# Will this change to a Trainium2 kernel pass its check?

The kernel runs 3 model parts in a row (beit, dsv2, gptneo) on the 8 cores of one Trainium2 chip. It is written with Tile and Bass and kept as a source tree under src/, which a build step joins into one file. The check builds it, runs it in the instruction-level simulator with the race detector on, and compares the outputs with a reference. The source before the change passes.

## The change

~~~diff
--- a/src/beit/attention.py
+++ b/src/beit/attention.py
@@ -1,32 +1,34 @@
 from concourse import mybir
+from src.beit.qkv import values
 from src.common.consts import first_column
 from src.common.order import NUMBER
 from src.common.sems import RING
 from src.common.softmax import attend
 ACT = mybir.ActivationFunctionType
-def run(nc, arena, c, t, s, at, values):
+SCORES = (0, 1, 2, 6)
+def run(nc, arena, c, t, s, at):
     bv = first_column("beit_b_v")
+    own = (slice(0, 64), slice(64, 128))
     for n in (NUMBER["beit.hank0"], NUMBER["beit.hank1"]):
         nc.tensor.wait_ge(s.ring[n % RING], 16 * (n // RING + 1))
-    def scores(n):
-        h, i = n // 4, n % 4
-        own, q = slice(h * 64, h * 64 + 64), slice(i * 128, (i + 1) * 128)
-        lo = 384 - 128 * i
-        nc.tensor.matmul(arena.bank(n % 3), c.flip[:], t.hank[:, h, lo:lo + 512], start=True, stop=False)
-        nc.tensor.matmul(arena.bank(n % 3), t.qT[own, q], t.kT[own, :], start=False, stop=True).then_inc(s.pe, 1)
-    def mix(h):
-        own = slice(h * 64, h * 64 + 64)
+    def scores(tiles):
+        for n in tiles:
+            lo = 384 - 128 * (n // 2)
+            nc.tensor.matmul(arena.bank(SCORES[n % 4]), c.flip[:], t.hank[:, n % 2, lo:lo + 512], start=True, stop=False)
+        for n in tiles:
+            q = slice(n // 2 * 128, n // 2 * 128 + 128)
+            nc.tensor.matmul(arena.bank(SCORES[n % 4]), t.qT[own[n % 2], q], t.kT[own[n % 2], :], start=False, stop=True).then_inc(s.pe, 1)
+    def mix(_):
         for r in range(4):
-            mm = nc.tensor.matmul(arena.banks[4 + h][own, :], t.v[:, r, own], t.pt[:, h, r, :], start=r == 0, stop=r == 3)
+            for h in range(2):
+                mm = nc.tensor.matmul(arena.banks[4][own[h], :], t.v[:, r, own[h]], t.pt[:, h, r, :], start=r == 0, stop=r == 3)
         mm.then_inc(s.pe, 1)
-    def leave(h):
-        own = slice(h * 64, h * 64 + 64)
-        nc.scalar.activation(t.mixT[own, :], arena.banks[4 + h][own, :], ACT.Identity,
-                             bias=c.cols_a[own, bv:bv + 1], scale=1.0).then_inc(s.act, 1)
-    nc.tensor.wait_ge(s.dve, at[2])
+    def leave(_):
+        nc.scalar.activation(t.mixT[:], arena.bank(4), ACT.Identity, bias=c.cols_a[:, bv:bv + 1], scale=1.0).then_inc(s.act, 1)
+    nc.tensor.wait_ge(s.dve, at[2] - 1)
     nc.tensor.wait_ge(s.act, at[1])
-    at, left = attend(nc, arena, c, s, at, [512] * 8, scores, t.p, t.small[:, 8:40], (3, 7),
-                      lambda n: t.pt[:, n // 4, :, n % 4 * 128:n % 4 * 128 + 128], (0, 1, 2, 4, 5, 6), {0: (5, (2, 3)), 1: (8, (6, 7))}, mix, leave, 6,
-                      lambda at: values(nc, arena, t, s, at))
+    at, left = attend(nc, arena, c, s, at, [512] * 8, SCORES, 2, scores, t.p, t.small[:, 8:40], (3, 7),
+                      lambda n: t.pt[:, n % 2, :, n // 2 * 128:n // 2 * 128 + 128], (0, 1, 2, 4, 5, 6), {0: (8, (6, 7))}, mix, leave,
+                      None, lambda n, pe, act: values(nc, arena, t, s, n, pe, act))
     return at
 
--- a/src/beit/qkv.py
+++ b/src/beit/qkv.py
@@ -28,16 +28,19 @@
     nc.scalar.wait_ge(s.dve, dve + 1)
     nc.scalar.activation(t.kT[:], arena.bank(5), ACT.Identity, bias=c.cols_a[:, bk:bk + 1], scale=1.0).then_inc(s.act, 1)
     return pe + 4, act + 1, dve + 3, pool
-def values(nc, arena, t, s, at):
-    pe, act, dve, pool = at
-    load = NUMBER["beit.wv"]
-    nc.tensor.wait_ge(s.ring[load % RING], 16 * (load // RING + 1))
-    for r in range(4):
-        for k in range(8):
-            mm = nc.tensor.matmul(arena.bank(7)[:, r * 128:(r + 1) * 128], t.hT[:, k, r * 128:(r + 1) * 128], t.wv[:, k, :],
-                                  start=k == 0, stop=k == 7)
+def values(nc, arena, t, s, r, pe, act):
+    if r == 0:
+        load = NUMBER["beit.wv"]
+        nc.tensor.wait_ge(s.ring[load % RING], 16 * (load // RING + 1))
+    if r > 3:
+        return pe, act
+    for k in range(8):
+        mm = nc.tensor.matmul(arena.bank(5)[:, r * 128:(r + 1) * 128], t.hT[:, k, r * 128:(r + 1) * 128], t.wv[:, k, :],
+                              start=k == 0, stop=k == 7)
+    if r < 3:
+        return pe, act
     mm.then_inc(s.pe, 1)
     nc.scalar.wait_ge(s.pe, pe + 1)
-    nc.scalar.copy(t.v[:, :, :], arena.bank(7).rearrange("p (r e) -> p r e", r=4)).then_inc(s.act, 1)
-    return pe + 1, act + 1, dve, pool
+    nc.scalar.copy(t.v[:, :, :], arena.bank(5).rearrange("p (r e) -> p r e", r=4)).then_inc(s.act, 1)
+    return pe + 1, act + 1
 
--- a/src/beit/stages.py
+++ b/src/beit/stages.py
@@ -38,7 +38,7 @@
         at = norm_in.run(nc, arena, c, t, s)
         done.update({(s.dve, at[2] + 1): [c.cols_a[:]], (s.dve, at[2] + 2): [c.cols_b[:]]})
         at = qkv.run(nc, arena, c, t, s, at)
-        at = mix.run(nc, arena, c, t, s, at, qkv.values)
+        at = mix.run(nc, arena, c, t, s, at)
         settle(done, s, at, [t.x, t.h, t.hT, t.stats, t.aggr, t.small, t.wq, t.wk, t.wv, t.qT, t.kT, t.v, t.p, t.pt, t.mixT, t.hank,
                              t.gb, c.eye, c.flip, c.ones, c.first, c.rows_a, c.rows_b, c.eps6, *arena.banks])
 def gains(k):
--- a/src/common/order.py
+++ b/src/common/order.py
@@ -4,9 +4,9 @@
     "dsv2.wkvr2", "dsv2.wkvr3", "dsv2.lift",
     "dsv2.wo",
     "dsv2.wg0",
-    "dsv2.wu0",
+    "dsv2.wu0", "dsv2.wg1",
     "gptneo.k0", "gptneo.k1",
-    "dsv2.wg1", "dsv2.wu1", "dsv2.sg1", "dsv2.su1", "dsv2.wd0", "dsv2.wd1", "dsv2.wd2", "dsv2.wd3",
+    "dsv2.wu1", "dsv2.sg1", "dsv2.su1", "dsv2.wd0", "dsv2.wd1", "dsv2.wd2", "dsv2.wd3",
     "gptneo.wq", "gptneo.wk", "gptneo.wv", "gptneo.v0", "gptneo.v1", "gptneo.bo", "gptneo.wo",
 )
 NUMBER = {name: n for n, name in enumerate(ORDER)}
--- a/src/common/softmax.py
+++ b/src/common/softmax.py
@@ -3,17 +3,21 @@
 ALU = mybir.AluOpType
 ACT = mybir.ActivationFunctionType
 AX = mybir.AxisListType
-def attend(nc, arena, c, s, at, widths, scores, p, m, turned, dst, on_act, after, mix, leave, idle=None, between=None):
+def attend(nc, arena, c, s, at, widths, ring, group, scores, p, m, turned, dst, on_act, after, mix, leave, idle=None, fill=None):
     pe, act, dve, pool = at
-    count = len(widths)
+    count, ahead = len(widths), len(ring) // group
     of_scores, of_exp, evac, left, due = {}, {}, {}, {}, []
-    for n in range(3):
-        scores(n)
-        pe += 1
-        of_scores[n] = pe
+    def form(g):
+        tiles = range(g * group, min((g + 1) * group, count))
+        scores(tiles)
+        for i, n in enumerate(tiles):
+            of_scores[n] = pe + i + 1
+        return len(tiles)
+    for g in range(ahead):
+        pe += form(g)
     for n in range(-1, count + 1):
         if n + 1 < count:
-            sb, pn, k = arena.bank((n + 1) % 3, widths[n + 1]), p[:, (n + 1) % 3, 0:widths[n + 1]], 4 * n + 4
+            sb, pn, k = arena.bank(ring[(n + 1) % len(ring)], widths[n + 1]), p[:, (n + 1) % 3, 0:widths[n + 1]], 4 * n + 4
             nc.vector.wait_ge(s.pe, of_scores[n + 1])
             nc.vector.tensor_reduce(m[:, k:k + 1], sb, AX.X, ALU.max, negate=True).then_inc(s.dve, 1)
             dve += 1
@@ -21,9 +25,6 @@
             nc.scalar.activation(pn, sb, ACT.Exp, bias=m[:, k:k + 1], scale=1.0, accum_out=m[:, k + 1:k + 2]).then_inc(s.act, 1)
             act += 1
             of_exp[n + 1] = act
-        if n == -1 and between:
-            pe, act, dve, pool = between((pe, act, dve, pool))
-            of_values = act
         if 0 <= n < count:
             pn, k, w = p[:, n % 3, 0:widths[n]], 4 * n, widths[n]
             nc.vector.wait_ge(s.act, of_exp[n])
@@ -34,18 +35,16 @@
             nc.tensor.wait_ge(s.dve, dve)
             if n >= 2:
                 nc.tensor.wait_ge(*evac[n - 2])
-            elif between:
-                nc.tensor.wait_ge(s.act, of_values)
             tp = arena.bank16(turned[n % 2])
             for r in range(w // 128):
                 turn = nc.tensor.transpose(tp[:, r * 128:(r + 1) * 128], pn[:, r * 128:(r + 1) * 128], c.eye[:])
             turn.then_inc(s.pe, 1)
             pe += 1
             of_turn = pe
-            if n + 3 < count:
-                scores(n + 3)
-                pe += 1
-                of_scores[n + 3] = pe
+            if (n + 1) % group == 0 and n + 1 + (ahead - 1) * group < count:
+                pe += form((n + 1) // group + ahead - 1)
+            if fill is not None:
+                pe, act = fill(n, pe, act)
             if idle is not None:
                 warm(nc, arena, c, idle, 1)
         for h, ready in due:
--- a/src/dsv2/attention.py
+++ b/src/dsv2/attention.py
@@ -8,7 +8,8 @@
         nc.vector.tensor_scalar(t.residg[:, m, :].rearrange("p (r c) -> p r c", r=6), t.resid[:, 2:8, m, :],
                                 c.cols_b[:, g + m:g + m + 1], None, ALU.mult)
 def run(nc, arena, c, t, s, at):
-    def scores(n):
+    def scores(tiles):
+        n = tiles[0]
         h, i = n // 3, n % 3
         q, out = slice(i * 128, (i + 1) * 128), arena.bank(n % 3, 128 * (i + 1))
         nc.tensor.matmul(out, t.qn[:, h, q], t.kn[:, h, 0:128 * (i + 1)], start=True, stop=False)
@@ -25,7 +26,7 @@
     nc.tensor.wait_ge(s.act, at[1])
     nc.tensor.wait_ge(s.dve, at[2])
     (pe, act, dve, pool), left = attend(
-        nc, arena, c, s, at, [128, 256, 384] * 2, scores, t.p, t.small[:, 4:28], (4, 7),
+        nc, arena, c, s, at, [128, 256, 384] * 2, (0, 1, 2), 1, scores, t.p, t.small[:, 4:28], (4, 7),
         lambda n: t.pt[:, n // 3, 0:n % 3 + 1, n % 3 * 128:n % 3 * 128 + 128], (1, 4), {0: (3, (1, 2)), 1: (6, (4, 5))}, mix, leave)
     return (pe, act, dve, pool), left[0]
 
--- a/src/dsv2/stages.py
+++ b/src/dsv2/stages.py
@@ -15,6 +15,8 @@
         scatter(cc, 2, beit.flat(t.resid), b.y0T[:].rearrange("p d (s k) c -> p (d s) (k c)", k=2))
         done = {}
         with tc.tile_critical(name="dsv2_entry", done=done):
+            nc.sync.wait_ge(s.pe, 2)
+            k.load(done, "dsv2.wu0", "dsv2.wg1")
             warm(nc, arena, c, 6, 4)
             at = latents.norm(nc, arena, c, t, s)
             at = latents.turn(nc, arena, c, t, s, at)
@@ -24,11 +26,8 @@
             settle(done, s, at, [t.wqc, t.latn, t.ktmp, t.krot, t.kcs, t.small, t.hT0, t.hT1, t.qn, t.qr, t.qtab,
                                  c.eye, c.ones, c.cols_b, c.eps6, *arena.banks])
         gather(cc, 3, beit.flat(t.lat), t.lsrc[:].rearrange("p k c -> p (k c)"))
-        beit.rows(k)
         done = {}
         with tc.tile_critical(name="dsv2_mix", done=done):
-            nc.sync.wait_ge(s.pe, 1)
-            k.load(done, "dsv2.wu0", "dsv2.wu0")
             warm(nc, arena, c, 0, 10)
             at = lift.run(nc, arena, c, t, s)
             at, first = mix.run(nc, arena, c, t, s, at)
@@ -37,6 +36,7 @@
                                  c.eye, c.ones, c.mask, c.cols_b, *arena.banks])
         for h, (dst, src) in enumerate(((t.mix0, t.mixs0), (t.mix1, t.mixs1))):
             gather(cc, 4 + h, dst[:], src[:])
+        beit.rows(k)
 def experts(k):
     nc, tc, arena, c, s, t = k.nc, k.tc, k.arena, k.c, k.s, k.d
     with tc.collective(replica_groups=EVERY, shared_outs=[x[:] for x in (t.xg0, t.xg1, t.ssall, t.x2all)], sems=4) as cc:
@@ -58,7 +58,7 @@
     done = {}
     with tc.tile_critical(name="dsv2_up", done=done):
         nc.sync.wait_ge(s.pe, 1)
-        k.load(done, "dsv2.wg1", "gptneo.wo")
+        k.load(done, "dsv2.wu1", "gptneo.wo")
         warm(nc, arena, c, 7, 3)
         at = hidden.up(nc, arena, c, t, s)
         settle(done, s, at, [t.xg0, t.xg1, t.wg, t.wu, t.ssall, t.rst, t.rstg, t.gates, t.t1, t.t2, t.sil, t.hid, c.ones, c.eye, c.ones32,
~~~

## Review

This read asks what the stages of dsv2, their waits on s.pe and their loads look like before the change.

~~~text
$ cat -n src/dsv2/stages.py | sed -n '1,75p'
1	from contextlib import contextmanager
2	from src.beit import stages as beit
3	from src.common.exchange import EVERY, gather, scatter
4	from src.common.sems import settle
5	from src.common.warm import warm
6	from src.dsv2 import attention as mix
7	from src.dsv2 import config, down as out_sums, experts as hidden, finish as total, latents, lift, out_proj, query, weights
8	from src.gptneo import stages as gptneo
9	def attention(k):
10	    nc, tc, arena, c, s, t, b = k.nc, k.tc, k.arena, k.c, k.s, k.d, k.b
11	    land = [t.hT0, t.hT1, t.resid, t.lat, t.mix0, t.mix1]
12	    with tc.collective(replica_groups=EVERY, shared_outs=[x[:] for x in land], sems=6) as cc:
13	        for n, (dst, src) in enumerate(((t.hT0, b.h00), (t.hT1, b.h01))):
14	            gather(cc, n, beit.flat(dst), src[:].rearrange("p k c -> p (k c)"))
15	        scatter(cc, 2, beit.flat(t.resid), b.y0T[:].rearrange("p d (s k) c -> p (d s) (k c)", k=2))
16	        done = {}
17	        with tc.tile_critical(name="dsv2_entry", done=done):
18	            warm(nc, arena, c, 6, 4)
19	            at = latents.norm(nc, arena, c, t, s)
20	            at = latents.turn(nc, arena, c, t, s, at)
21	            done[(s.dve, at[2])] = [t.lsrc[:]]
22	            query.first_half(nc, arena, t)
23	            at = query.second_half(nc, arena, t, s, at)
24	            settle(done, s, at, [t.wqc, t.latn, t.ktmp, t.krot, t.kcs, t.small, t.hT0, t.hT1, t.qn, t.qr, t.qtab,
25	                                 c.eye, c.ones, c.cols_b, c.eps6, *arena.banks])
26	        gather(cc, 3, beit.flat(t.lat), t.lsrc[:].rearrange("p k c -> p (k c)"))
27	        beit.rows(k)
28	        done = {}
29	        with tc.tile_critical(name="dsv2_mix", done=done):
30	            nc.sync.wait_ge(s.pe, 1)
31	            k.load(done, "dsv2.wu0", "dsv2.wu0")
32	            warm(nc, arena, c, 0, 10)
33	            at = lift.run(nc, arena, c, t, s)
34	            at, first = mix.run(nc, arena, c, t, s, at)
35	            done[(s.act, first)] = [t.mixs0[:]]
36	            settle(done, s, at, [t.lat, t.latv, t.lift, t.kn, t.v, t.qn, t.qr, t.p, t.pt, t.small, t.mixs1, t.resid, t.residg,
37	                                 c.eye, c.ones, c.mask, c.cols_b, *arena.banks])
38	        for h, (dst, src) in enumerate(((t.mix0, t.mixs0), (t.mix1, t.mixs1))):
39	            gather(cc, 4 + h, dst[:], src[:])
40	def experts(k):
41	    nc, tc, arena, c, s, t = k.nc, k.tc, k.arena, k.c, k.s, k.d
42	    with tc.collective(replica_groups=EVERY, shared_outs=[x[:] for x in (t.xg0, t.xg1, t.ssall, t.x2all)], sems=4) as cc:
43	        done = {}
44	        with tc.tile_critical(name="dsv2_out", done=done):
45	            nc.sync.wait_ge(s.pe, 1)
46	            k.load(done, "gptneo.k0", "gptneo.k1")
47	            warm(nc, arena, c, 3, 16)
48	            at = out_proj.run(nc, arena, c, t, s)
49	            done.update({(s.dve, 1): [t.xgs0[:]], (s.dve, 4): [t.xgs1[:]], (s.dve, 5): [t.x2T[:]]})
50	            settle(done, s, at, [t.wo, t.mix0, t.mix1, t.resid, t.residg, t.x2T, t.sq, t.ssrow, c.ones, c.eye, c.cols_b,
51	                                 *[arena.banks[i] for i in (0, 1, 2, 3)]])
52	        gather(cc, 0, t.xg0[:], t.xgs0[:])
53	        gather(cc, 1, t.xg1[:], t.xgs1[:])
54	        gather(cc, 2, t.ssall[:], t.ssrow[:], "R p c -> S (R p) c")
55	        gather(cc, 3, t.x2all[:], t.x2T[:, :, 368:384], "R p m c -> S p R m c")
56	    gptneo.keys(k, 0)
57	    gptneo.keys(k, 1)
58	    done = {}
59	    with tc.tile_critical(name="dsv2_up", done=done):
60	        nc.sync.wait_ge(s.pe, 1)
61	        k.load(done, "dsv2.wg1", "gptneo.wo")
62	        warm(nc, arena, c, 7, 3)
63	        at = hidden.up(nc, arena, c, t, s)
64	        settle(done, s, at, [t.xg0, t.xg1, t.wg, t.wu, t.ssall, t.rst, t.rstg, t.gates, t.t1, t.t2, t.sil, t.hid, c.ones, c.eye, c.ones32,
65	                             c.eps6, *[arena.banks[i] for i in (0, 1, 2, 3, 4, 7)]])
66	@contextmanager
67	def sums(k):
68	    t, g = k.d, k.g
69	    land = [t.yall0, t.yall1, t.y16all, t.y1all0, t.y1all1, g.mixall, g.oall]
70	    with k.tc.collective(replica_groups=EVERY, shared_outs=[x[:] for x in land] + [k.rows0[:, :]], sems=8) as cc:
71	        yield cc
72	def last_tokens(k, cc):
73	    nc, arena, s, t = k.nc, k.arena, k.s, k.d
74	    done = {}
75	    with k.tc.tile_critical(name="dsv2_last", done=done):
~~~

Before the change dsv2_mix loads dsv2.wu0 after s.pe reaches 1 and dsv2_up loads from dsv2.wg1; the change puts dsv2.wu0 and dsv2.wg1 into dsv2_entry. The s.pe values at entry, the ring counts and the attend banks are open points. The numbering of dsv2.wg1 moves in src/common/order.py. This read asks for the complete order of loads before the change, so that ring slots can be computed.

~~~text
$ cat -n src/common/order.py | sed -n '1,12p'
1	ORDER = (
2	    "beit.x0", "beit.x1", "beit.x2", "beit.x3", "beit.wq", "beit.wk", "beit.wv", "beit.hank0", "beit.hank1", "dsv2.wqr", "beit.wo",
3	    "beit.wup", "beit.wdn", "dsv2.cs0", "dsv2.cs1", "dsv2.cs2", "dsv2.cs3", "dsv2.gates", "dsv2.wkvr0", "dsv2.wkvr1",
4	    "dsv2.wkvr2", "dsv2.wkvr3", "dsv2.lift",
5	    "dsv2.wo",
6	    "dsv2.wg0",
7	    "dsv2.wu0",
8	    "gptneo.k0", "gptneo.k1",
9	    "dsv2.wg1", "dsv2.wu1", "dsv2.sg1", "dsv2.su1", "dsv2.wd0", "dsv2.wd1", "dsv2.wd2", "dsv2.wd3",
10	    "gptneo.wq", "gptneo.wk", "gptneo.wv", "gptneo.v0", "gptneo.v1", "gptneo.bo", "gptneo.wo",
11	)
12	NUMBER = {name: n for n, name in enumerate(ORDER)}
~~~

common/order.py numbers dsv2.wu0 25, gptneo.k0 26, gptneo.k1 27 and dsv2.wg1 28; the change makes dsv2.wg1 26, gptneo.k0 27 and gptneo.k1 28. This read asks how many ring slots there are and what settle does.

~~~text
$ cat -n src/common/sems.py | sed -n '1,12p'
1	RING = 24
2	class Sems:
3	    def __init__(self, tc):
4	        self.pe, self.act, self.dve, self.pool, self.sp = (tc.alloc_semaphore(n) for n in ("pe", "act", "dve", "pool", "sp"))
5	        self.rows = tc.alloc_semaphore("rows")
6	        self.first = tc.alloc_semaphore("first")
7	        self.cols_a, self.cols_b = tc.alloc_semaphore("cols_a"), tc.alloc_semaphore("cols_b")
8	        self.ring = [tc.alloc_semaphore(f"ring{i}") for i in range(RING)]
9	def settle(done, s, at, tensors):
10	    for sem, value in zip((s.pe, s.act, s.dve, s.pool), at):
11	        if value:
12	            done.setdefault((sem, value), []).extend(x[:] for x in tensors)
~~~

RING is 24 in src/common/sems.py, so numbers from 24 on reuse slots: dsv2.wu0 takes slot 1, dsv2.wg1 slot 2 after the change, and the gptneo.k loads slots 3 and 4. This read asks how attend orders banks, turns and mixes.

~~~text
$ cat -n src/common/softmax.py | sed -n '1,80p'
1	from concourse import mybir
2	from src.common.warm import warm
3	ALU = mybir.AluOpType
4	ACT = mybir.ActivationFunctionType
5	AX = mybir.AxisListType
6	def attend(nc, arena, c, s, at, widths, scores, p, m, turned, dst, on_act, after, mix, leave, idle=None, between=None):
7	    pe, act, dve, pool = at
8	    count = len(widths)
9	    of_scores, of_exp, evac, left, due = {}, {}, {}, {}, []
10	    for n in range(3):
11	        scores(n)
12	        pe += 1
13	        of_scores[n] = pe
14	    for n in range(-1, count + 1):
15	        if n + 1 < count:
16	            sb, pn, k = arena.bank((n + 1) % 3, widths[n + 1]), p[:, (n + 1) % 3, 0:widths[n + 1]], 4 * n + 4
17	            nc.vector.wait_ge(s.pe, of_scores[n + 1])
18	            nc.vector.tensor_reduce(m[:, k:k + 1], sb, AX.X, ALU.max, negate=True).then_inc(s.dve, 1)
19	            dve += 1
20	            nc.scalar.wait_ge(s.dve, dve)
21	            nc.scalar.activation(pn, sb, ACT.Exp, bias=m[:, k:k + 1], scale=1.0, accum_out=m[:, k + 1:k + 2]).then_inc(s.act, 1)
22	            act += 1
23	            of_exp[n + 1] = act
24	        if n == -1 and between:
25	            pe, act, dve, pool = between((pe, act, dve, pool))
26	            of_values = act
27	        if 0 <= n < count:
28	            pn, k, w = p[:, n % 3, 0:widths[n]], 4 * n, widths[n]
29	            nc.vector.wait_ge(s.act, of_exp[n])
30	            nc.vector.reciprocal(m[:, k + 2:k + 3], m[:, k + 1:k + 2]).then_inc(s.dve, 1)
31	            nc.vector.wait_ge(s.dve, dve + 1)
32	            nc.vector.tensor_scalar(pn, pn, m[:, k + 2:k + 3], None, ALU.mult).then_inc(s.dve, 1)
33	            dve += 2
34	            nc.tensor.wait_ge(s.dve, dve)
35	            if n >= 2:
36	                nc.tensor.wait_ge(*evac[n - 2])
37	            elif between:
38	                nc.tensor.wait_ge(s.act, of_values)
39	            tp = arena.bank16(turned[n % 2])
40	            for r in range(w // 128):
41	                turn = nc.tensor.transpose(tp[:, r * 128:(r + 1) * 128], pn[:, r * 128:(r + 1) * 128], c.eye[:])
42	            turn.then_inc(s.pe, 1)
43	            pe += 1
44	            of_turn = pe
45	            if n + 3 < count:
46	                scores(n + 3)
47	                pe += 1
48	                of_scores[n + 3] = pe
49	            if idle is not None:
50	                warm(nc, arena, c, idle, 1)
51	        for h, ready in due:
52	            nc.scalar.wait_ge(s.pe, ready)
53	            leave(h)
54	            act += 1
55	            left[h] = act
56	        due = []
57	        if n >= 1:
58	            w = widths[n - 1]
59	            src = arena.bank16(turned[(n - 1) % 2])[:, 0:w].rearrange("p (r t) -> p r t", t=128)
60	            if n - 1 in on_act:
61	                nc.scalar.wait_ge(s.pe, before_turn)
62	                nc.scalar.copy(dst(n - 1), src).then_inc(s.act, 1)
63	                act += 1
64	                evac[n - 1] = (s.act, act)
65	            else:
66	                nc.vector.wait_ge(s.pe, before_turn)
67	                nc.vector.tensor_copy(dst(n - 1), src).then_inc(s.dve, 1)
68	                dve += 1
69	                evac[n - 1] = (s.dve, dve)
70	        if n >= 0:
71	            before_turn = of_turn
72	        for h, (last, tiles) in after.items():
73	            if n == last:
74	                for i in tiles:
75	                    nc.tensor.wait_ge(*evac[i])
76	                mix(h)
77	                pe += 1
78	                due.append((h, pe))
79	    for h, ready in due:
80	        nc.scalar.wait_ge(s.pe, ready)
~~~

The old attend guarded p slot reuse because scores(n + 3) followed turn n on the tensor engine; the new pre-formed tiles 0 to 3 lose that for slot 0. This read asks which banks and s.dve counts qkv leaves, since the new wait is at[2] - 1.

~~~text
$ cat -n src/beit/qkv.py | sed -n '1,42p'
1	from concourse import mybir
2	from src.beit import config
3	from src.beit.norm_in import ON_ACT
4	from src.common.consts import first_column, keep_columns, turn_columns
5	from src.common.order import NUMBER
6	from src.common.sems import RING
7	ALU = mybir.AluOpType
8	ACT = mybir.ActivationFunctionType
9	def run(nc, arena, c, t, s, at):
10	    pe, act, dve, pool = at
11	    bq, bk = first_column("beit_b_q"), first_column("beit_b_k")
12	    for n in (NUMBER["beit.wq"], NUMBER["beit.wk"]):
13	        nc.tensor.wait_ge(s.ring[n % RING], 16 * (n // RING + 1))
14	    for k in range(8):
15	        on_act = sum(j in ON_ACT for j in range(k + 1))
16	        nc.tensor.wait_ge(s.act, act - 4 + on_act)
17	        nc.tensor.wait_ge(s.dve, dve - 4 + k + 1 - on_act)
18	        for bank, w in ((4, t.wq), (5, t.wk)):
19	            mm = nc.tensor.matmul(arena.bank(bank), w[:, k, :], t.hT[:, k, :], start=k == 0, stop=k == 7)
20	            if k == 7:
21	                mm.then_inc(s.pe, 1)
22	    for n, group in enumerate("ab"):
23	        turn_columns(nc, arena, c, s, group, 7 - n)
24	        nc.vector.wait_ge(s.pe, pe + 3 + n)
25	        keep_columns(nc, arena, c, s, group, 7 - n)
26	    nc.vector.wait_ge(s.dve, dve + 1)
27	    nc.vector.tensor_scalar(t.qT[:], arena.bank(4), c.cols_a[:, bq:bq + 1], config.SCALE, ALU.add, ALU.mult).then_inc(s.dve, 1)
28	    nc.scalar.wait_ge(s.dve, dve + 1)
29	    nc.scalar.activation(t.kT[:], arena.bank(5), ACT.Identity, bias=c.cols_a[:, bk:bk + 1], scale=1.0).then_inc(s.act, 1)
30	    return pe + 4, act + 1, dve + 3, pool
31	def values(nc, arena, t, s, at):
32	    pe, act, dve, pool = at
33	    load = NUMBER["beit.wv"]
34	    nc.tensor.wait_ge(s.ring[load % RING], 16 * (load // RING + 1))
35	    for r in range(4):
36	        for k in range(8):
37	            mm = nc.tensor.matmul(arena.bank(7)[:, r * 128:(r + 1) * 128], t.hT[:, k, r * 128:(r + 1) * 128], t.wv[:, k, :],
38	                                  start=k == 0, stop=k == 7)
39	    mm.then_inc(s.pe, 1)
40	    nc.scalar.wait_ge(s.pe, pe + 1)
41	    nc.scalar.copy(t.v[:, :, :], arena.bank(7).rearrange("p (r e) -> p r e", r=4)).then_inc(s.act, 1)
42	    return pe + 1, act + 1, dve, pool
~~~

qkv.py returns dve + 3, and lines 22 to 27 put keep_columns for a and b on nc.vector before the t.qT write, whose increment seems last; at[2] - 1 could then miss it. This read asks how many s.dve increments keep_columns makes.

~~~text
$ cat -n src/common/consts.py | sed -n '24,65p'
24	    "b": [("dsv2_g_a", 16), ("dsv2_g_c", 4), ("dsv2_g_m", 2), ("gptneo_g_a", 16), ("gptneo_b_a", 16)],
25	}
26	def first_column(name):
27	    for group in COLUMNS.values():
28	        at = 0
29	        for key, n in group:
30	            if key == name:
31	                return at
32	            at += n
33	    raise KeyError(name)
34	def build(nc, c):
35	    g = nc.gpsimd
36	    g.memset(c.ones[:], 1.0)
37	    g.memset(c.ones32[:], 1.0)
38	    g.affine_select(c.eye[:], c.ones[:], [[-1, P]], ALU.is_equal, 0.0, base=0, channel_multiplier=1)
39	    g.affine_select(c.flip[:], c.ones[:], [[1, P]], ALU.is_equal, 0.0, base=1 - P, channel_multiplier=1)
40	    g.affine_select(c.eye32[:], c.ones32[:], [[-1, P]], ALU.is_equal, 0.0, base=0, channel_multiplier=1)
41	    g.memset(c.halves[:], 0.0)
42	    for at in (-64, 0, 64):
43	        g.affine_select(c.halves[:], c.halves[:], [[-1, P]], ALU.not_equal, 0.5, base=at, channel_multiplier=1)
44	    g.memset(c.eps6[:], 1e-6)
45	    g.memset(c.eps5[:], 1e-5)
46	    g.memset(c.mask[:], 0.0)
47	    g.affine_select(c.mask[:], c.mask[:], [[-1, P]], ALU.is_ge, MASKED, base=0, channel_multiplier=1)
48	def load_columns(nc, c, s, ins):
49	    for group, rows, sem in (("a", c.rows_a, s.cols_a), ("b", c.rows_b, s.cols_b)):
50	        at = 0
51	        for key, n in COLUMNS[group]:
52	            nc.scalar.dma_start(rows[at:at + n, :], ins[key][:].rearrange("(k p) -> k p", p=P)).then_inc(sem, 16)
53	            at += n
54	def load_first(nc, c, s, ins):
55	    for n, key in enumerate(("beit_g_a", "beit_b_a")):
56	        nc.scalar.dma_start(c.first[:, n, :], ins[key][:].rearrange("(p k) -> p k", k=8)).then_inc(s.first, 16)
57	def turn_columns(nc, arena, c, s, group, bank):
58	    n = sum(n for _, n in COLUMNS[group])
59	    rows, sem = (c.rows_a, s.cols_a) if group == "a" else (c.rows_b, s.cols_b)
60	    nc.tensor.wait_ge(sem, 16 * len(COLUMNS[group]))
61	    nc.tensor.transpose(arena.bank16(bank)[:, 0:n], rows[0:n, :], c.eye[0:n, 0:n]).then_inc(s.pe, 1)
62	def keep_columns(nc, arena, c, s, group, bank):
63	    n = sum(n for _, n in COLUMNS[group])
64	    cols = c.cols_a if group == "a" else c.cols_b
65	    nc.vector.tensor_copy(cols[:, 0:n], arena.bank16(bank)[:, 0:n]).then_inc(s.dve, 1)
~~~

keep_columns makes one s.dve increment per group, so the t.qT write of qkv.py line 27 brings the third and the tensor wait at[2] - 1 stops at the second. This read asks whether norm_in returns an exact dve count and which banks it leaves busy.

~~~text
$ cat -n src/beit/norm_in.py | sed -n '1,48p'
1	from concourse import mybir
2	from src.common.order import NUMBER
3	from src.common.sems import RING
4	from src.common.warm import warm
5	ALU = mybir.AluOpType
6	ACT = mybir.ActivationFunctionType
7	ON_ACT = (2, 3, 6, 7)
8	OF_STATS, OF_MEAN, OF_H = (1, 3, 6, 9), (2, 4, 7, 10), (5, 8, 11, 13)
9	def statistics(nc, c, t, s, i):
10	    load, var, rstd = NUMBER[f"beit.x{i}"], t.aggr[:, i, 1:2], t.small[:, i:i + 1]
11	    nc.vector.wait_ge(s.ring[load % RING], 16 * (load // RING + 1))
12	    nc.vector.bn_stats(t.stats[:, i, 0, :], t.x[:, i, 0:512])
13	    nc.vector.bn_stats(t.stats[:, i, 1, :], t.x[:, i, 512:1024]).then_inc(s.dve, 1)
14	    nc.vector.wait_ge(s.dve, OF_STATS[i])
15	    nc.vector.bn_aggr(t.aggr[:, i, :], t.stats[:, i, :, :]).then_inc(s.dve, 1)
16	    nc.scalar.wait_ge(s.dve, OF_MEAN[i])
17	    nc.scalar.activation(rstd, var, ACT.Ln, bias=c.eps6[:]).then_inc(s.act, 1)
18	    nc.scalar.wait_ge(s.act, 2 * i + 1)
19	    nc.scalar.activation(rstd, rstd, ACT.Exp, scale=-0.5).then_inc(s.act, 1)
20	def centre(nc, arena, c, t, s, i):
21	    nc.vector.wait_ge(s.act, 2 * i + 2)
22	    nc.vector.tensor_scalar(t.h[:, i, :], t.x[:, i, :], t.aggr[:, i, 0:1], t.small[:, i:i + 1],
23	                            ALU.subtract, ALU.mult).then_inc(s.dve, 1)
24	    nc.tensor.wait_ge(s.dve, OF_H[i])
25	    for k in range(8):
26	        out = arena.bank16(k // 2)[:, (k % 2) * 512 + i * 128:(k % 2) * 512 + (i + 1) * 128]
27	        turn = nc.tensor.transpose(out, t.h[:, i, k:1024:8], c.eye[:])
28	        if i == 3 and k % 2:
29	            turn.then_inc(s.pe, 1)
30	def run(nc, arena, c, t, s):
31	    statistics(nc, c, t, s, 0)
32	    for i in range(3):
33	        statistics(nc, c, t, s, i + 1)
34	        centre(nc, arena, c, t, s, i)
35	        warm(nc, arena, c, 5, 4)
36	    nc.vector.wait_ge(s.first, 32)
37	    nc.vector.tensor_copy(t.gb[:], c.first[:]).then_inc(s.dve, 1)
38	    centre(nc, arena, c, t, s, 3)
39	    for k in range(8):
40	        src = arena.bank16(k // 2)[:, (k % 2) * 512:(k % 2 + 1) * 512]
41	        gain, bias = t.gb[:, 0, k:k + 1], t.gb[:, 1, k:k + 1]
42	        if k in ON_ACT:
43	            nc.scalar.wait_ge(s.pe, 1 + k // 2)
44	            nc.scalar.activation(t.hT[:, k, :], src, ACT.Identity, bias=bias, scale=gain).then_inc(s.act, 1)
45	        else:
46	            nc.vector.wait_ge(s.pe, 1 + k // 2)
47	            nc.vector.tensor_scalar(t.hT[:, k, :], src, gain, bias, ALU.mult, ALU.add).then_inc(s.dve, 1)
48	    return 4, 12, 17, 0
~~~

norm_in.py returns 4, 12, 17, 0, and its s.dve increments count 8 in statistics, 4 in centre, 1 for t.gb and 4 for t.hT, so 17 is exact and t.qT is the twentieth. This read asks how the readers of dsv2.wg and dsv2.wu wait for their loads.

~~~text
$ cat -n src/dsv2/experts.py | sed -n '1,51p'
1	from concourse import mybir
2	from src.common.order import NUMBER
3	from src.common.sems import RING
4	from src.dsv2.config import HID_TILES
5	ALU = mybir.AluOpType
6	ACT = mybir.ActivationFunctionType
7	def one(nc, arena, t, s, w, name, bank, j, n):
8	    out = arena.bank(bank, 384, rows=n)
9	    for part in {0: (f"w{name}0",), 3: (f"w{name}1",), 5: (f"s{name}1",)}.get(j, ()):
10	        load = NUMBER["dsv2." + part]
11	        nc.tensor.wait_ge(s.ring[load % RING], 16 * (load // RING + 1))
12	    for m, xg in enumerate((t.xg0, t.xg1)):
13	        for r in range(8):
14	            mm = nc.tensor.matmul(out, w[:, 2 * r + m, j * 128:j * 128 + n], xg[:, r, :], start=m == 0 and r == 0, stop=m == 1 and r == 7)
15	    return mm
16	def inverse_root(nc, arena, c, t, s):
17	    ss = arena.bank(4, 384)
18	    nc.tensor.matmul(ss, c.ones32[0:8, :], t.ssall[:], start=True, stop=True).then_inc(s.pe, 1)
19	    nc.scalar.wait_ge(s.pe, 3)
20	    nc.scalar.activation(t.rst[:], ss, ACT.Ln, bias=c.eps6[:], scale=1.0 / 2048).then_inc(s.act, 1)
21	    nc.scalar.wait_ge(s.act, 1)
22	    nc.scalar.activation(t.rst[:], t.rst[:], ACT.Exp, scale=-0.5).then_inc(s.act, 1)
23	    nc.vector.wait_ge(s.act, 2)
24	    for i in range(2):
25	        nc.vector.tensor_tensor(t.rstg[:, i, :], t.rst[:], t.gates[:, i, :], ALU.mult).then_inc(s.dve, 1)
26	def up(nc, arena, c, t, s):
27	    for j, n in enumerate(HID_TILES):
28	        b = j % 2
29	        if j >= 2:
30	            nc.tensor.wait_ge(s.dve, 3 * (j - 2) + 3)
31	        one(nc, arena, t, s, t.wg, "g", b, j, n).then_inc(s.pe, 1)
32	        if j >= 2:
33	            nc.tensor.wait_ge(s.dve, 3 * (j - 2) + 4)
34	        one(nc, arena, t, s, t.wu, "u", 2 + b, j, n).then_inc(s.pe, 1)
35	        if j == 0:
36	            inverse_root(nc, arena, c, t, s)
37	        of_gate, of_up = (1, 2) if j == 0 else (2 * j + 2, 2 * j + 3)
38	        t1, t2, sil = t.t1[0:n, b, :], t.t2[0:n, b, :], t.sil[0:n, b, :]
39	        scale = t.rst[0:n, :] if j == 6 else t.rstg[0:n, 1 if j == 5 else 0, :]
40	        nc.vector.wait_ge(s.pe, of_gate)
41	        if j == 0:
42	            nc.vector.wait_ge(s.dve, 2)
43	        nc.vector.tensor_tensor(t1, arena.bank(b, 384, rows=n), t.rst[0:n, :], ALU.mult).then_inc(s.dve, 1)
44	        nc.scalar.wait_ge(s.dve, 3 * j + 3)
45	        nc.scalar.activation(sil, t1, ACT.Silu).then_inc(s.act, 1)
46	        nc.vector.wait_ge(s.pe, of_up)
47	        nc.vector.tensor_tensor(t2, arena.bank(2 + b, 384, rows=n), scale, ALU.mult).then_inc(s.dve, 1)
48	        nc.vector.wait_ge(s.act, j + 3)
49	        nc.vector.wait_ge(s.dve, 3 * j + 4)
50	        nc.vector.tensor_tensor(t.hid[0:n, j, :], t2, sil, ALU.mult).then_inc(s.dve, 1)
51	    return 15, 9, 23, 0
~~~

experts.py waits for w0 at j 0 and w1 at j 3 through NUMBER. The early load in dsv2_entry is still open. This read asks how many s.pe increments latents.norm and latents.turn bring, which decides whether nc.sync.wait_ge(s.pe, 2) can be met.

~~~text
$ cat -n src/dsv2/latents.py | sed -n '1,53p'
1	from concourse import mybir
2	from src.common.consts import first_column
3	from src.common.order import NUMBER
4	from src.common.sems import RING
5	ALU = mybir.AluOpType
6	ACT = mybir.ActivationFunctionType
7	def project(nc, arena, b, t, s, p):
8	    for part in (p // 2 * 2, p // 2 * 2 + 1) if p % 2 == 0 else ():
9	        load = NUMBER[f"dsv2.wkvr{part}"]
10	        nc.tensor.wait_ge(s.ring[load % RING], 16 * (load // RING + 1))
11	    nc.tensor.wait_ge(s.dve, 3 * p + 3)
12	    last = []
13	    for out, cols in ((arena.bank(0, rows=64), slice(0, 512)), (arena.bank(3, 64, rows=64), slice(512, 576))):
14	        for k in (2 * p, 2 * p + 1):
15	            for half in range(2):
16	                mm = nc.tensor.matmul(out, b.y0g[:, half, k, :], t.wkvr[:, 8 * half + k, cols],
17	                                      start=k == 0 and half == 0, stop=k == 7 and half == 1)
18	        last.append(mm)
19	    return last
20	def norm(nc, arena, c, t, s):
21	    lat, rot = arena.bank(0, rows=64), arena.bank(3, 64, rows=64)
22	    root, total, k512, scale = (t.small[0:64, i:i + 1] for i in range(4))
23	    nc.scalar.activation(k512, root, ACT.Square, scale=512.0 ** -0.5).then_inc(s.act, 1)
24	    nc.scalar.activation(t.latn[:], lat, ACT.Square, accum_out=total).then_inc(s.act, 1)
25	    nc.scalar.wait_ge(s.act, 2)
26	    nc.scalar.activation(total, total, ACT.Ln, bias=c.eps6[0:64, :], scale=k512).then_inc(s.act, 1)
27	    nc.scalar.wait_ge(s.act, 3)
28	    nc.scalar.activation(total, total, ACT.Exp, scale=-0.5).then_inc(s.act, 1)
29	    nc.vector.scalar_tensor_tensor(t.ktmp[:, 0, :], rot, root, t.kcs[:, 0:64], ALU.mult, ALU.mult)
30	    nc.vector.scalar_tensor_tensor(t.ktmp[:, 1, 0:32], rot[:, 32:64], root, t.kcs[:, 64:96], ALU.mult, ALU.mult)
31	    nc.vector.scalar_tensor_tensor(t.ktmp[:, 1, 32:64], rot[:, 0:32], root, t.kcs[:, 96:128], ALU.mult, ALU.mult).then_inc(s.dve, 1)
32	    nc.vector.wait_ge(s.dve, 1)
33	    for d in range(2):
34	        add = nc.vector.tensor_tensor(t.krot[:, d, :], t.ktmp[:, 0, :], t.ktmp[:, 1, :], ALU.add)
35	    add.then_inc(s.dve, 1)
36	    nc.vector.wait_ge(s.act, 4)
37	    nc.vector.tensor_tensor(scale, root, total, ALU.mult).then_inc(s.dve, 1)
38	    nc.vector.wait_ge(s.dve, 3)
39	    nc.vector.tensor_scalar(t.latn[:], lat, scale, None, ALU.mult).then_inc(s.dve, 1)
40	    return 0, 4, 4, 0
41	def turn(nc, arena, c, t, s, at):
42	    pe, act, dve, pool = at
43	    g = first_column("dsv2_g_c")
44	    tp = arena.bank16(5)
45	    nc.tensor.wait_ge(s.dve, dve)
46	    for k in range(4):
47	        nc.tensor.transpose(tp[:, k * 64:(k + 1) * 64], t.latn[:, k * 128:(k + 1) * 128], c.eye[0:64, 0:64])
48	    nc.tensor.transpose(tp[:, 256:320], t.krot[:, :, :].rearrange("p d c -> p (d c)"), c.eye[0:64, 0:64]).then_inc(s.pe, 1)
49	    nc.vector.wait_ge(s.pe, pe + 1)
50	    nc.vector.tensor_tensor(t.lsrc[:, 0:4, :], tp[:, 0:256].rearrange("p (k t) -> p k t", k=4),
51	                            c.cols_b[:, g:g + 4].unsqueeze(2).broadcast_to([128, 4, 64]), ALU.mult)
52	    nc.vector.tensor_copy(t.lsrc[:, 4, :], tp[:, 256:320]).then_inc(s.dve, 1)
53	    return pe + 1, act, dve + 1, pool
~~~

latents.turn adds 1 to s.pe and norm adds 0. This read asks whether query brings s.pe to 2 in dsv2_entry.

~~~text
$ cat -n src/dsv2/query.py | sed -n '1,22p'
1	from concourse import mybir
2	from src.dsv2 import config
3	ALU = mybir.AluOpType
4	BANKS = (4, 1, 2, 7)
5	def first_half(nc, arena, t):
6	    for k in range(4):
7	        for n, bank in enumerate(BANKS):
8	            nc.tensor.matmul(arena.bank(bank, 384), t.wqc[:, k, n * 128:(n + 1) * 128], t.hT0[:, 2:8, k, :], start=k == 0, stop=False)
9	def second_half(nc, arena, t, s, at):
10	    pe, act, dve, pool = at
11	    for n, bank in enumerate(BANKS):
12	        out = arena.bank(bank, 384)
13	        for k in range(4):
14	            mm = nc.tensor.matmul(out, t.wqc[:, 4 + k, n * 128:(n + 1) * 128], t.hT1[:, 2:8, k, :], start=False, stop=k == 3)
15	        mm.then_inc(s.pe, 1)
16	        if n % 2:
17	            nc.vector.wait_ge(s.pe, pe + n + 1)
18	            nc.vector.tensor_tensor(t.qr[:, n // 2, :], out, t.qtab[:], ALU.mult).then_inc(s.dve, 1)
19	        else:
20	            nc.scalar.wait_ge(s.pe, pe + n + 1)
21	            nc.scalar.mul(t.qn[:, n // 2, :], out, config.SCALE).then_inc(s.act, 1)
22	    return pe + 4, act + 2, dve + 2, pool
~~~

query.second_half adds 4 to the 1 of latents.turn, so the sync wait for 2 in dsv2_entry can be met. The lines leave one hazard open, the t.qT read behind s.dve at[2] - 1. The check is to show whether the detector reports it.

## Verdict

1. The change pairs beit score tiles, adds bank 6, moves values to bank 5 and mix to bank 4, loads dsv2.wu0 and dsv2.wg1 in dsv2_entry, and moves beit.rows.
2. Loads: experts.py waits by NUMBER; s.pe reaches 1 + 4 = 5, so the wait for 2 is met.
3. p slots: exps 3, 4, 5 and 7 follow evacuations 0, 1, 2 and 4 on ACT; exp 6 follows the pair formed after turn 3. Score banks are rewritten after turns 1 and 3, which follow their exps.
4. Bank 4: the heads use different partitions, and evac 6 follows the t.v copy on ACT. Banks 3, 5, 6 and 7 are released by act 13 and dve 19.
5. t.qT: norm_in returns dve 17; qkv.py adds keep_columns a (18), keep_columns b (19), then the t.qT write on nc.vector (20). The old tensor wait was at[2] = 20. The new one is 19, and attend and scores add no wait before the first t.qT read.
6. The act wait (13) covers t.kT, whose writer waits only for dve 18. Nothing orders the t.qT write before the tensor read: a data race. The last lines of attend were not read.

Forecast: data race.

## The check

~~~text
tile_stack_beit_dsv2_gptneo.py: 44 modules, 1667 lines
E   concourse.bass_interp.WorkerRaceCondition: Worker process crashed during simulation: 1 (exit code 1), 2 (exit code 1), 3 (exit code 1), 4 (exit code 1), 5 (exit code 1), 6 (exit code 1), 7 (exit code 1), 8 (exit code 1)
E   Worker 1 raised bass_rust.RaceCondition: Single-core race (core 0)
E   READ(timed_kernel/beit.qT_118) without proper synchronization with prior op WRITE(timed_kernel/beit.qT_118) which is DVE instruction #24, but this READ is only synchronized with DVE instructions through #23.
E   Prior Instruction I-527 : DVE TensorScalarPtr wait:S[dve]>=18 out=[dt.bfloat16@timed_kernel/beit.qT_118_set:[[512, 128], [1, 512]]] in=[dt.float32@bank4_set:[[512, 128], [1, 512]], dt.float32@timed_kernel/const.cols_a_103_set:[[64, 128], [1, 1]], 0.125] op0=AluOpType.add reverse0=False op1=AluOpType.mult reverse1=False apply_transpose=False is_tensor_scalar_addr=False is_scalar_tensor_tensor=False is_tensor_tensor_scan=False negate_second_output=False  update:S[dve]++1 layer=timed_kernel
E   Current Instruction I-536 :  PE Matmult out=[dt.float32@bank0_set:[[512, 128], [1, 512]]] in=[dt.bfloat16@timed_kernel/beit.kT_119_set:[[512, 64], [1, 512]], dt.bfloat16@timed_kernel/beit.qT_118_set:[[512, 64], [1, 128]]] start_tensor_calc=False stop_tensor_calc=True tile_size=(64, 128) tile_position=(0, 0)  update:S[pe]++1 layer=timed_kernel
E   Prior WRITE AP: PhysicalAccessPattern(ap=[[512, 128], [1, 512]], offset=0, dtype=dt.bfloat16, dynamic_ap_info=None, memref='timed_kernel/beit.qT_118', memsetref='timed_kernel/beit.qT_118_set', shape_register=None, bass_ap=None)
E   Current READ AP: PhysicalAccessPattern(ap=[[512, 64], [1, 128]], offset=0, dtype=dt.bfloat16, dynamic_ap_info=None, memref='timed_kernel/beit.qT_118', memsetref='timed_kernel/beit.qT_118_set', shape_register=None, bass_ap=None)
E   Shadow view of prior WRITE:230
E   Shadow view of current READ:246
E   Prior Instruction Traceback:
E     File "test_sim_stack_beit_dsv2_gptneo.py", line 1161, in test_tile_stack_beit_dsv2_gptneo
E       _rtest()
E     File "test_sim_stack_beit_dsv2_gptneo.py", line 867, in test_tile_stack_beit_dsv2_gptneo
E       _ret = tile_stack_beit_dsv2_gptneo_kernel(tc, ins, outs)
E     File "src/main.py:6, in tile_stack_beit_dsv2_gptneo_kernel
E       schedule__run(tc, ins, outs)
E     File "src/schedule.py:29, in schedule__run
E       beit_stages__attention(k)
E     File "src/beit/stages.py:40, in beit_stages__attention
E       at = beit_qkv__run(nc, arena, c, t, s, at)
E     File "src/beit/qkv.py:27, in beit_qkv__run
E       nc.vector.tensor_scalar(t.qT[:], arena.bank(4), c.cols_a[:, bq:bq + 1], beit_config__SCALE, beit_qkv__ALU.add, beit_qkv__ALU.mult).then_inc(s.dve, 1)
E   Current Instruction Traceback:
E     File "test_sim_stack_beit_dsv2_gptneo.py", line 1161, in test_tile_stack_beit_dsv2_gptneo
E       _rtest()
E     File "test_sim_stack_beit_dsv2_gptneo.py", line 867, in test_tile_stack_beit_dsv2_gptneo
E       _ret = tile_stack_beit_dsv2_gptneo_kernel(tc, ins, outs)
E     File "src/main.py:6, in tile_stack_beit_dsv2_gptneo_kernel
E       schedule__run(tc, ins, outs)
E     File "src/schedule.py:29, in schedule__run
E       beit_stages__attention(k)
E     File "src/beit/stages.py:41, in beit_stages__attention
E       at = beit_attention__run(nc, arena, c, t, s, at)
E     File "src/beit/attention.py:30, in beit_attention__run
E       at, left = common_softmax__attend(nc, arena, c, s, at, [512] * 8, beit_attention__SCORES, 2, scores, t.p, t.small[:, 8:40], (3, 7),
E     File "src/common/softmax.py:17, in common_softmax__attend
E       pe += form(g)
E     File "src/common/softmax.py:12, in form
E       scores(tiles)
E     File "src/beit/attention.py:20, in scores
E       nc.tensor.matmul(arena.bank(beit_attention__SCORES[n % 4]), t.qT[own[n % 2], q], t.kT[own[n % 2], :], start=False, stop=True).then_inc(s.pe, 1)
E   caused by RuntimeError: in instruction I-536: OpDebugInfo(OpDebugInfoData { op_name: None, tensorizer_id: None, filename: Some("tile_stack_beit_dsv2_gptneo.py"), lineno: Some(356), bass_funcname: Some("beit_attention__run.<locals>.scores"), kernel_name: Some("test_tile_stack_beit_dsv2_gptneo:timed_kernel"), 
E   (The other workers' errors are in this exception's `raised`, and on stderr.)
1 failed
~~~

## Finding the cause

The check answered that the detector reports it: the PE Matmult read of beit.qT is synchronized with DVE only through instruction 23, while the write is 24. This read asks how the changed src/beit/attention.py places its waits around the flips and the first t.qT read.

~~~text
$ cat -n src/beit/attention.py | sed -n '1,34p'
1	from concourse import mybir
2	from src.beit.qkv import values
3	from src.common.consts import first_column
4	from src.common.order import NUMBER
5	from src.common.sems import RING
6	from src.common.softmax import attend
7	ACT = mybir.ActivationFunctionType
8	SCORES = (0, 1, 2, 6)
9	def run(nc, arena, c, t, s, at):
10	    bv = first_column("beit_b_v")
11	    own = (slice(0, 64), slice(64, 128))
12	    for n in (NUMBER["beit.hank0"], NUMBER["beit.hank1"]):
13	        nc.tensor.wait_ge(s.ring[n % RING], 16 * (n // RING + 1))
14	    def scores(tiles):
15	        for n in tiles:
16	            lo = 384 - 128 * (n // 2)
17	            nc.tensor.matmul(arena.bank(SCORES[n % 4]), c.flip[:], t.hank[:, n % 2, lo:lo + 512], start=True, stop=False)
18	        for n in tiles:
19	            q = slice(n // 2 * 128, n // 2 * 128 + 128)
20	            nc.tensor.matmul(arena.bank(SCORES[n % 4]), t.qT[own[n % 2], q], t.kT[own[n % 2], :], start=False, stop=True).then_inc(s.pe, 1)
21	    def mix(_):
22	        for r in range(4):
23	            for h in range(2):
24	                mm = nc.tensor.matmul(arena.banks[4][own[h], :], t.v[:, r, own[h]], t.pt[:, h, r, :], start=r == 0, stop=r == 3)
25	        mm.then_inc(s.pe, 1)
26	    def leave(_):
27	        nc.scalar.activation(t.mixT[:], arena.bank(4), ACT.Identity, bias=c.cols_a[:, bv:bv + 1], scale=1.0).then_inc(s.act, 1)
28	    nc.tensor.wait_ge(s.dve, at[2] - 1)
29	    nc.tensor.wait_ge(s.act, at[1])
30	    at, left = attend(nc, arena, c, s, at, [512] * 8, SCORES, 2, scores, t.p, t.small[:, 8:40], (3, 7),
31	                      lambda n: t.pt[:, n % 2, :, n // 2 * 128:n // 2 * 128 + 128], (0, 1, 2, 4, 5, 6), {0: (8, (6, 7))}, mix, leave,
32	                      None, lambda n, pe, act: values(nc, arena, t, s, n, pe, act))
33	    return at
~~~

This read asks whether attend in the changed src/common/softmax.py holds any tensor wait before form calls scores for the first tiles.

~~~text
$ cat -n src/common/softmax.py | sed -n '1,80p'
1	from concourse import mybir
2	from src.common.warm import warm
3	ALU = mybir.AluOpType
4	ACT = mybir.ActivationFunctionType
5	AX = mybir.AxisListType
6	def attend(nc, arena, c, s, at, widths, ring, group, scores, p, m, turned, dst, on_act, after, mix, leave, idle=None, fill=None):
7	    pe, act, dve, pool = at
8	    count, ahead = len(widths), len(ring) // group
9	    of_scores, of_exp, evac, left, due = {}, {}, {}, {}, []
10	    def form(g):
11	        tiles = range(g * group, min((g + 1) * group, count))
12	        scores(tiles)
13	        for i, n in enumerate(tiles):
14	            of_scores[n] = pe + i + 1
15	        return len(tiles)
16	    for g in range(ahead):
17	        pe += form(g)
18	    for n in range(-1, count + 1):
19	        if n + 1 < count:
20	            sb, pn, k = arena.bank(ring[(n + 1) % len(ring)], widths[n + 1]), p[:, (n + 1) % 3, 0:widths[n + 1]], 4 * n + 4
21	            nc.vector.wait_ge(s.pe, of_scores[n + 1])
22	            nc.vector.tensor_reduce(m[:, k:k + 1], sb, AX.X, ALU.max, negate=True).then_inc(s.dve, 1)
23	            dve += 1
24	            nc.scalar.wait_ge(s.dve, dve)
25	            nc.scalar.activation(pn, sb, ACT.Exp, bias=m[:, k:k + 1], scale=1.0, accum_out=m[:, k + 1:k + 2]).then_inc(s.act, 1)
26	            act += 1
27	            of_exp[n + 1] = act
28	        if 0 <= n < count:
29	            pn, k, w = p[:, n % 3, 0:widths[n]], 4 * n, widths[n]
30	            nc.vector.wait_ge(s.act, of_exp[n])
31	            nc.vector.reciprocal(m[:, k + 2:k + 3], m[:, k + 1:k + 2]).then_inc(s.dve, 1)
32	            nc.vector.wait_ge(s.dve, dve + 1)
33	            nc.vector.tensor_scalar(pn, pn, m[:, k + 2:k + 3], None, ALU.mult).then_inc(s.dve, 1)
34	            dve += 2
35	            nc.tensor.wait_ge(s.dve, dve)
36	            if n >= 2:
37	                nc.tensor.wait_ge(*evac[n - 2])
38	            tp = arena.bank16(turned[n % 2])
39	            for r in range(w // 128):
40	                turn = nc.tensor.transpose(tp[:, r * 128:(r + 1) * 128], pn[:, r * 128:(r + 1) * 128], c.eye[:])
41	            turn.then_inc(s.pe, 1)
42	            pe += 1
43	            of_turn = pe
44	            if (n + 1) % group == 0 and n + 1 + (ahead - 1) * group < count:
45	                pe += form((n + 1) // group + ahead - 1)
46	            if fill is not None:
47	                pe, act = fill(n, pe, act)
48	            if idle is not None:
49	                warm(nc, arena, c, idle, 1)
50	        for h, ready in due:
51	            nc.scalar.wait_ge(s.pe, ready)
52	            leave(h)
53	            act += 1
54	            left[h] = act
55	        due = []
56	        if n >= 1:
57	            w = widths[n - 1]
58	            src = arena.bank16(turned[(n - 1) % 2])[:, 0:w].rearrange("p (r t) -> p r t", t=128)
59	            if n - 1 in on_act:
60	                nc.scalar.wait_ge(s.pe, before_turn)
61	                nc.scalar.copy(dst(n - 1), src).then_inc(s.act, 1)
62	                act += 1
63	                evac[n - 1] = (s.act, act)
64	            else:
65	                nc.vector.wait_ge(s.pe, before_turn)
66	                nc.vector.tensor_copy(dst(n - 1), src).then_inc(s.dve, 1)
67	                dve += 1
68	                evac[n - 1] = (s.dve, dve)
69	        if n >= 0:
70	            before_turn = of_turn
71	        for h, (last, tiles) in after.items():
72	            if n == last:
73	                for i in tiles:
74	                    nc.tensor.wait_ge(*evac[i])
75	                mix(h)
76	                pe += 1
77	                due.append((h, pe))
78	    for h, ready in due:
79	        nc.scalar.wait_ge(s.pe, ready)
80	        leave(h)
~~~

Line 28 of src/beit/attention.py is the tensor wait on s.dve before scores, and lines 6 to 17 of softmax.py show form called with no tensor wait ahead of it. Does a wait for at[2] between the flips and the first t.qT read clear the race?

The message names the PE Matmult at src/beit/attention.py line 20, which reads beit.qT while synchronized with DVE through instruction 23; the write at src/beit/qkv.py line 27 is DVE instruction 24. norm_in leaves s.dve at 17, the two keep_columns calls of qkv.py line 25 bring 18 and 19, and the t.qT write brings 20, which is at[2]. Line 28 of attention.py, set by the change, waits for at[2] - 1 = 19 instead of at[2]. That frees the bank that keep_columns read, so the flip matmuls may start early, yet lines 18 to 20 read t.qT with no further wait. The s.act wait of line 29 follows the t.kT write, which itself waits for dve + 1 = 18, so it does not order the t.qT write either.

~~~diff
--- a/src/beit/attention.py
+++ b/src/beit/attention.py
@@ -15,6 +15,8 @@
         for n in tiles:
             lo = 384 - 128 * (n // 2)
             nc.tensor.matmul(arena.bank(SCORES[n % 4]), c.flip[:], t.hank[:, n % 2, lo:lo + 512], start=True, stop=False)
+        if tiles[0] == 0:
+            nc.tensor.wait_ge(s.dve, at[2])
         for n in tiles:
             q = slice(n // 2 * 128, n // 2 * 128 + 128)
             nc.tensor.matmul(arena.bank(SCORES[n % 4]), t.qT[own[n % 2], q], t.kT[own[n % 2], :], start=False, stop=True).then_inc(s.pe, 1)
~~~

The race on beit.qT should go away, since the tensor engine waits for s.dve 20 after the first two flips and before the first t.qT read; later groups follow in tensor order. The check likely passes, as the other accesses traced so far are ordered.

~~~text
tile_stack_beit_dsv2_gptneo.py: 44 modules, 1669 lines
Relative error of output 0 in the simulator: 3.509e-03
Relative error of output 1 in the simulator: 5.953e-03
Relative error of output 2 in the simulator: 6.323e-03
1 passed
~~~

## Why

In src/beit/qkv.py the two keep_columns calls raise s.dve from 17 to 18 and 19, and the t.qT write on nc.vector raises it to 20, the value passed on as at[2]. The change made the tensor engine wait in src/beit/attention.py for at[2] - 1, and the score matmul then read t.qT. The s.act wait did not help, because the t.kT write behind it waits for s.dve 18. The check raised RaceCondition on beit.qT: the PE read was synchronized through DVE instruction 23, the write being 24. With a wait for at[2] added between the first two flip matmuls and the first t.qT read, and nothing else altered, the check passed.

Here the first t.qT read raced behind a wait for 19 and held behind one for 20, placed before the flips or after the first two.

Read before the verdict: src/dsv2/stages.py:1-75, src/common/order.py:1-12, src/common/sems.py:1-12, src/common/softmax.py:1-80, src/beit/qkv.py:1-42, src/common/consts.py:24-65, src/beit/norm_in.py:1-48, src/dsv2/experts.py:1-51, src/dsv2/latents.py:1-53, src/dsv2/query.py:1-22.
